# Will this change to a Trainium2 kernel pass its check?

The kernel runs 3 model parts in a row (nomic, lumina, bloom560) on the 8 cores of one Trainium2 chip. It is written with Tile and Bass and kept as a source tree under src/, which a build step joins into one file. The check builds it, runs it in the instruction-level simulator with the race detector on, and compares the outputs with a reference. The source before the change passes.

## The change

~~~diff
--- a/src/lumina/ffn.py
+++ b/src/lumina/ffn.py
@@ -43,12 +43,13 @@
         k.free[bank] = act.do([done], nc.scalar.copy, part[:, :, o : o + 2, :].rearrange("p r o j -> p o r j"), src)
         next(side, None)
     k.t[f"l_hid_free{q % 2}"] = done
-def rows(k, q, by_pe=False):
+def rows(k, q, pe_bank=None):
     nc, pe, act, dve = k.nc, k.pe, k.act, k.dve
-    parts, yT, x = k.at(f"l_sum{q}"), k.at("l_yT"), k.at("l_res")[:, :, 32 * q : 32 * q + 32]
-    if by_pe:
-        total = k.bank(3)[:, 0:384]
-        pe.wait(k.free[3])
+    parts, yT, x = k.at(f"l_sum{q}"), k.at(f"l_yT{q % 2}"), k.at("l_res")[:, :, 32 * q : 32 * q + 32]
+    bank = pe_bank or 3
+    if pe_bank:
+        total = k.bank(bank)[:, 0:384]
+        pe.wait(k.free[bank])
         for r in range(8):
             inst = nc.tensor.matmul(total, k.ident, parts[:, r, :], start=r == 0, stop=r == 7)
         done = pe.tick(inst)
@@ -62,16 +63,17 @@
             done = dve.do([dve.now], nc.vector.tensor_tensor, s[:, n, :], s[:, n, :], s[:, m, :], ADD)
             yield
     gate = mod(k, 5).unsqueeze(2).to_broadcast([128, KB, 32])
-    k.free[3] = done = dve.do([done, k.free[3]], nc.vector.tensor_tensor, k.at("l_y")[:], total.rearrange("p (b j) -> p b j", b=KB), gate, MUL)
+    k.free[bank] = done = dve.do([done, k.free[bank], k.t.get(f"l_y{q % 2}")], nc.vector.tensor_tensor, k.at(f"l_y{q % 2}")[:], total.rearrange("p (b j) -> p b j", b=KB), gate, MUL)
     yield
-    ready = dve.do([done], nc.vector.tensor_tensor, yT[:], k.at("l_y")[:], x, ADD)
+    ready = k.t[f"l_y{q % 2}"] = dve.do([done, k.t.get(f"l_yT{q % 2}")], nc.vector.tensor_tensor, yT[:], k.at(f"l_y{q % 2}")[:], x, ADD)
     yield
     for half in range(2):
         yield
-        ps = k.bank(3, BF)[0:32, 0:768]
-        pe.wait(ready, k.free[3])
+        ps = k.bank(bank, BF)[0:32, 0:768]
+        pe.wait(ready, k.free[bank])
         for i in range(6):
             inst = nc.tensor.transpose(ps[:, 128 * i : 128 * i + 128], yT[:, 6 * half + i, :], k.ident)
         lane, copy = (act, nc.scalar.copy) if half else (dve, nc.vector.tensor_copy)
-        ready = k.free[3] = lane.do([pe.tick(inst)], copy, k.at(f"l_rows{q}")[:, 768 * half : 768 * half + 768], ps)
+        k.t[f"l_yT{q % 2}"] = pe.tick(inst)
+        ready = k.free[bank] = lane.do([k.t[f"l_yT{q % 2}"]], copy, k.at(f"l_rows{q}")[:, 768 * half : 768 * half + 768], ps)
 
--- a/src/lumina/plan.py
+++ b/src/lumina/plan.py
@@ -25,7 +25,7 @@
     over = {**pack(tail["l_tanh0"].at, ("l_mT", (128, KB, OWN), BF), ("l_sq", (128, KB, OWN), BF)), **pack(tail["l_h0"].at, ("l_xb", (128, KB, OWN), BF))}
     assert tail["l_hid1"].end <= attn["b_keys"].at and tail["l_res"].end <= at
     down = pack(attn["b_keys"].at, *((f"l_part{i}", (128, 8, KB, 32), BF) for i in range(2)))
-    last = pack(tail["l_c"].at, ("l_y", (128, KB, 32), F32), ("l_yT", (128, KB, 32), BF))
+    last = pack(tail["l_c"].at, ("l_y0", (128, KB, 32), F32), ("l_y1", (128, KB, 32), F32), ("l_yT0", (128, KB, 32), BF), ("l_yT1", (128, KB, 32), BF))
     sums = pack(tail["l_hid1"].end, ("l_s", (128, 4, KB * 32), F32))
     return {**front, **attn, **tail, **over, **down, **last, **sums}
 def loads_mod(ins):
--- a/src/schedule.py
+++ b/src/schedule.py
@@ -105,7 +105,7 @@
     ex.send("sum2", flat(k.at("l_part0")))
     ex.send_to_first({"y1_0": k.at("l_rows0")[:]})
     with section(k, "lumina_ffn3"):
-        side = both(l_ffn.rows(k, 1), after(12, l_ffn.rows(k, 2)), after(9, b_ffn.steps(k)))
+        side = both(l_ffn.rows(k, 1), after(9, b_ffn.steps(k)))
         l_ffn.hidden(k, 3, side)
         l_ffn.down(k, 3, side)
     ex.send("sum3", flat(k.at("l_part1")))
@@ -113,11 +113,11 @@
         for _ in side:
             pass
     ex.send("b_parts", k.at("b_part")[:])
-    ex.send_to_first({f"y1_{q}": k.at(f"l_rows{q}")[:] for q in (1, 2)}, lambda: [store_y1(k, ex, q) for q in range(3)])
+    ex.send_to_first({"y1_1": k.at("l_rows1")[:]}, lambda: [store_y1(k, ex, q) for q in range(2)])
     with section(k, "lumina_rows3"):
-        for _ in l_ffn.rows(k, 3, by_pe=True):
+        for _ in both(l_ffn.rows(k, 2, 2), l_ffn.rows(k, 3, 3)):
             pass
-    ex.send_to_first({"y1_3": k.at("l_rows3")[:]}, lambda: store_y1(k, ex, 3))
+    ex.send_to_first({f"y1_{q}": k.at(f"l_rows{q}")[:] for q in (2, 3)}, lambda: [store_y1(k, ex, q) for q in (2, 3)])
     with section(k, "bloom_final"):
         final.run(k)
     k.nc.scalar.dma_start(k.outs[2][:, :], k.at("b_y2")[:])
~~~

## Review

The diff moves rows 2 and 3 of src/schedule.py into one interleaved section and changes which y1 rows each send carries. This look reads the lines around those hunks: what runs before lumina_ffn3, what do both and after do, and which sends lie between the row steps?

~~~text
$ cat -n src/schedule.py | sed -n '66,130p'
66	    with section(k, "lumina_oproj"):
67	        setup.run(k, 1)
68	        l_oproj.run(k)
69	    for q in range(4):
70	        with section(k, f"lumina_h{q}"):
71	            l_oproj.quarter(k, q)
72	        ex.send(f"h2_{q}", k.at(f"l_h{q}")[:].rearrange("p b j -> p (b j)"))
73	    ex.send("x16", k.at("b_x16")[:].rearrange("p b t -> p (b t)"))
74	    with section(k, "bloom_keys"):
75	        cache.keys(k, range(8, 16), 2, act_only=True)
76	        warm(k, 4, 8)
77	def after(n, side):
78	    for _ in range(n):
79	        yield
80	    yield from side
81	def both(*sides):
82	    while [side for side in sides if next(side, side) is not side]:
83	        yield
84	def lumina_ffn_and_bloom(k, ex):
85	    with section(k, "lumina_ffn0"):
86	        l_ffn.take(k)
87	        side = first.steps(k)
88	        l_ffn.hidden(k, 0, side)
89	        l_ffn.down(k, 0, side)
90	    ex.send("b_part0", k.at("b_part0")[:].rearrange("p b t -> p (b t)"))
91	    ex.send("sum0", flat(k.at("l_part0")))
92	    side = after(8, b_attend.steps(k))
93	    with section(k, "lumina_ffn1"):
94	        l_ffn.hidden(k, 1, side)
95	        l_ffn.down(k, 1, side)
96	    ex.send("sum1", flat(k.at("l_part1")))
97	    ex.next_group()
98	    with section(k, "lumina_ffn2"):
99	        rows = l_ffn.rows(k, 0)
100	        l_ffn.hidden(k, 2, both(side, rows))
101	        l_ffn.down(k, 2, both(side, rows))
102	        for _ in both(side, rows):
103	            pass
104	    ex.send("b_mix", k.at("b_mix")[:])
105	    ex.send("sum2", flat(k.at("l_part0")))
106	    ex.send_to_first({"y1_0": k.at("l_rows0")[:]})
107	    with section(k, "lumina_ffn3"):
108	        side = both(l_ffn.rows(k, 1), after(12, l_ffn.rows(k, 2)), after(9, b_ffn.steps(k)))
109	        l_ffn.hidden(k, 3, side)
110	        l_ffn.down(k, 3, side)
111	    ex.send("sum3", flat(k.at("l_part1")))
112	    with section(k, "bloom_parts"):
113	        for _ in side:
114	            pass
115	    ex.send("b_parts", k.at("b_part")[:])
116	    ex.send_to_first({f"y1_{q}": k.at(f"l_rows{q}")[:] for q in (1, 2)}, lambda: [store_y1(k, ex, q) for q in range(3)])
117	    with section(k, "lumina_rows3"):
118	        for _ in l_ffn.rows(k, 3, by_pe=True):
119	            pass
120	    ex.send_to_first({"y1_3": k.at("l_rows3")[:]}, lambda: store_y1(k, ex, 3))
121	    with section(k, "bloom_final"):
122	        final.run(k)
123	    k.nc.scalar.dma_start(k.outs[2][:, :], k.at("b_y2")[:])
124	    for q in range(4):
125	        k.nc.scalar.dma_start(quarter(k, q)[0], k.at(f"l_rows{q}")[:])
126	def flat(part):
127	    return part[:].rearrange("p r b j -> p r (b j)")
128	def quarter(k, q):
129	    return k.outs[1][:, :].rearrange("(h r j) c -> h r j c", h=2, r=8)[q // 2, :, q % 2 * 32 : q % 2 * 32 + 32, :]
130	def store_y1(k, ex, q):
~~~

Lines 81-83 of src/schedule.py advance each generator once per round, so the two last row generators will alternate; lines 112-114 drain the old side work before b_parts at line 115. Hazards to settle are the l_y and l_yT placement, bank 2, per-quarter waits, and the send grouping. From the ffn.py hunk: which banks and waits do hidden, down and rows use?

~~~text
$ cat -n src/lumina/ffn.py | sed -n '1,78p'
1	from src.common.names import ADD, BF, MUL, TANH
2	from src.lumina.config import FB, KB
3	from src.lumina.mod import mod
4	def take(k):
5	    units = {n: [k.stream.take(f"l_{n}", *([None] if n == "down" else [])) for _ in range(3)] for n in ("gate", "up", "down")}
6	    k.t["l_units"] = units
7	    k.t["l_gate"], k.t["l_up"] = (lambda b, f, n=n: units[n][b // 4][:, b % 4, f * 128 : f * 128 + 128] for n in ("gate", "up"))
8	    k.t["l_down"] = lambda b, o: units["down"][o // 4][:, b, o % 4 * 128 : o % 4 * 128 + 128]
9	def hidden(k, q, side):
10	    nc, pe, act, dve = k.nc, k.pe, k.act, k.dve
11	    x, hid = k.at(f"l_h2_{q}")[:].rearrange("p r (b j) -> p b r j", b=KB), k.at(f"l_hid{q % 2}")
12	    act_free = k.t.get(f"l_hid_free{q % 2}")
13	    for f in range(FB):
14	        i = f % 2
15	        banks, done = (4 + i, 6 + i), []
16	        tanh, silu = k.at(f"l_tanh{i}"), k.at(f"l_silu{i}")
17	        for bank, w in zip(banks, (k.t["l_gate"], k.t["l_up"])):
18	            ps = k.bank(bank)[:, 0:256]
19	            pe.wait(k.free[bank])
20	            for b in range(KB):
21	                inst = nc.tensor.matmul(ps, w(b, f), x[:, b], start=b == 0, stop=b == KB - 1)
22	            done.append(pe.tick(inst))
23	            if bank == banks[0]:
24	                t = act.do([done[0], k.t.get(f"l_tanh{i}")], nc.scalar.activation, tanh[:], ps, TANH, scale=0.5)
25	                s = k.free[bank] = k.t[f"l_tanh{i}"] = dve.do([t], nc.vector.scalar_tensor_tensor, silu[:], tanh[:], 1.0, ps, ADD, MUL)
26	            next(side, None)
27	        if (q, f) == (3, FB - 1):
28	            for unit in k.t["l_units"]["gate"] + k.t["l_units"]["up"]:
29	                k.stream.release(unit, done[1])
30	        k.free[banks[1]] = k.t["l_hid"] = dve.do([s, done[1], act_free], nc.vector.scalar_tensor_tensor, hid[:, f, :], silu[:], 0.5, ps, MUL, MUL)
31	def down(k, q, side):
32	    nc, pe, act = k.nc, k.pe, k.act
33	    part, hid = k.at(f"l_part{q % 2}"), k.at(f"l_hid{q % 2}")
34	    pe.wait(k.t["l_hid"], *(unit.ready for unit in k.t["l_units"]["down"]))
35	    for o in range(0, KB, 2):
36	        bank = 4 + o // 2 % 4
37	        pe.wait(k.free[bank])
38	        for i in range(2):
39	            for b in range(FB):
40	                inst = nc.tensor.matmul(k.bank(bank)[:, 256 * i : 256 * i + 256], k.t["l_down"](b, o + i), hid[:, b, :], start=b == 0, stop=b == FB - 1)
41	        done = pe.tick(inst)
42	        src = k.bank(bank).rearrange("p (o r j) -> p o r j", o=2, r=8)
43	        k.free[bank] = act.do([done], nc.scalar.copy, part[:, :, o : o + 2, :].rearrange("p r o j -> p o r j"), src)
44	        next(side, None)
45	    k.t[f"l_hid_free{q % 2}"] = done
46	def rows(k, q, by_pe=False):
47	    nc, pe, act, dve = k.nc, k.pe, k.act, k.dve
48	    parts, yT, x = k.at(f"l_sum{q}"), k.at("l_yT"), k.at("l_res")[:, :, 32 * q : 32 * q + 32]
49	    if by_pe:
50	        total = k.bank(3)[:, 0:384]
51	        pe.wait(k.free[3])
52	        for r in range(8):
53	            inst = nc.tensor.matmul(total, k.ident, parts[:, r, :], start=r == 0, stop=r == 7)
54	        done = pe.tick(inst)
55	    else:
56	        s = k.at("l_s")
57	        total = s[:, 0, :]
58	        for n in range(4):
59	            dve.do([], nc.vector.tensor_tensor, s[:, n, :], parts[:, n, :], parts[:, n + 4, :], ADD)
60	            yield
61	        for n, m in ((0, 2), (1, 3), (0, 1)):
62	            done = dve.do([dve.now], nc.vector.tensor_tensor, s[:, n, :], s[:, n, :], s[:, m, :], ADD)
63	            yield
64	    gate = mod(k, 5).unsqueeze(2).to_broadcast([128, KB, 32])
65	    k.free[3] = done = dve.do([done, k.free[3]], nc.vector.tensor_tensor, k.at("l_y")[:], total.rearrange("p (b j) -> p b j", b=KB), gate, MUL)
66	    yield
67	    ready = dve.do([done], nc.vector.tensor_tensor, yT[:], k.at("l_y")[:], x, ADD)
68	    yield
69	    for half in range(2):
70	        yield
71	        ps = k.bank(3, BF)[0:32, 0:768]
72	        pe.wait(ready, k.free[3])
73	        for i in range(6):
74	            inst = nc.tensor.transpose(ps[:, 128 * i : 128 * i + 128], yT[:, 6 * half + i, :], k.ident)
75	        lane, copy = (act, nc.scalar.copy) if half else (dve, nc.vector.tensor_copy)
76	        ready = k.free[3] = lane.do([pe.tick(inst)], copy, k.at(f"l_rows{q}")[:, 768 * half : 768 * half + 768], ps)
~~~

The row generators alternate by lines 81-83 of src/schedule.py, and the plan.py hunk enlarges the group that starts at l_c from two tiles to four. Which tiles follow l_c, at what sizes, and which of them are still live during the row steps?

~~~text
$ cat -n src/lumina/plan.py | sed -n '1,60p'
1	from src.common.arena import end, pack
2	from src.common.names import BF, F32
3	from src.common.stream import matrix
4	from src.lumina.config import KB, KT, OWN
5	def persist(at):
6	    return pack(
7	        at, ("l_cond", (128, 2, 12), F32), ("l_c12", (128, 12), BF), ("l_own", (128, 9), F32), ("l_mod", (128, 8, 9), F32), ("l_scale", (128, 2, 12), F32),
8	        ("l_shift", (128, 12), BF), ("l_xT", (128, 6, OWN), BF), ("l_ln", (128, OWN), F32), ("l_r", (128, OWN), F32),
9	    )
10	def folded(at):
11	    return pack(at, ("l_w", (128, 6, 576), BF), ("l_wt", (128, 576), F32), ("l_bias", (128, 576), BF), ("l_ones", (128, 128), BF))
12	def work(heads, at):
13	    front = pack(
14	        at, ("l_c6", (128, 6, OWN), F32), ("l_sq6", (128, 6, OWN), BF), ("l_z", (128, 6, OWN), BF),
15	        ("l_cos", (128, KT, 32), BF), ("l_sin", (128, KT, 32), BF), ("l_gain", (128, 2, 64), BF), ("l_tabs", (128, 2, 2, KT, 64), BF),
16	        *((f"l_{n}{i}", s, t) for i in range(2) for n, s, t in (
17	            ("raw", (128, 6, 64), BF), ("ra", (128, 6, 64), BF), ("rb", (128, 6, 64), BF), ("rot", (128, 6, 64), BF),
18	            ("sqh", (128, 6, 64), BF), ("ss", (128, 6), F32), ("lnh", (128, 6), F32), ("rs", (128, 6), F32))),
19	    )
20	    attn = pack(at, ("l_pT0", (128, KT, 512), BF), ("l_pT1", (128, KT, 512), BF), ("b_keys", (128, 16, 2, 4, 64), BF))
21	    tail = pack(
22	        heads, ("l_res", (128, KB, OWN), F32), *((f"l_h{q}", (128, KB, 32), BF) for q in range(4)), ("l_c", (128, KB, OWN), F32),
23	        *((f"l_{n}{i}", (128, 256), F32) for i in range(2) for n in ("tanh", "silu")), *((f"l_hid{i}", (128, 4, 256), BF) for i in range(2)),
24	    )
25	    over = {**pack(tail["l_tanh0"].at, ("l_mT", (128, KB, OWN), BF), ("l_sq", (128, KB, OWN), BF)), **pack(tail["l_h0"].at, ("l_xb", (128, KB, OWN), BF))}
26	    assert tail["l_hid1"].end <= attn["b_keys"].at and tail["l_res"].end <= at
27	    down = pack(attn["b_keys"].at, *((f"l_part{i}", (128, 8, KB, 32), BF) for i in range(2)))
28	    last = pack(tail["l_c"].at, ("l_y", (128, KB, 32), F32), ("l_yT", (128, KB, 32), BF))
29	    sums = pack(tail["l_hid1"].end, ("l_s", (128, 4, KB * 32), F32))
30	    return {**front, **attn, **tail, **over, **down, **last, **sums}
31	def loads_mod(ins):
32	    w = ins["lumina_w_mod"]
33	    return [("l_wmod", (128, 4, 384), [(0, w[u * 512 : u * 512 + 512, c * 384 : c * 384 + 384])]) for c in range(3) for u in range(3)]
34	def loads(ins):
35	    qkv = []
36	    for u in range(4):
37	        rows = slice(u * 384, u * 384 + 384)
38	        qkv.append(("l_qkv", (128, 3, 576), [(192 * i, ins[f"lumina_w_{n}"][rows, :]) for i, n in enumerate("kqv")]))
39	    ffn = [unit for n in ("gate", "up", "down") for unit in matrix(f"l_{n}", ins[f"lumina_w_{n}"], 4, 512)]
40	    return qkv, matrix("l_o", ins["lumina_w_o"], 4, 512), ffn
~~~

The send_to_first calls at lines 116 and 120 of src/schedule.py change their contents, and their callbacks call store_y1, defined at line 130. Where are send_to_first, next_group, store_y1 and the y1 buffers defined and used?

~~~text
$ grep -rnE 'send_to_first|next_group|store_y1|y1_|l_rows|l_yT|l_y\b|"l_c"' src
src/schedule.py:58:    ex.send_to_first({"y0": k.at("n_y0")[:].rearrange("p h c -> p (h c)")}, lambda: store_y0(k, ex))
src/schedule.py:59:    ex.next_group()
src/schedule.py:97:    ex.next_group()
src/schedule.py:106:    ex.send_to_first({"y1_0": k.at("l_rows0")[:]})
src/schedule.py:116:    ex.send_to_first({f"y1_{q}": k.at(f"l_rows{q}")[:] for q in (1, 2)}, lambda: [store_y1(k, ex, q) for q in range(3)])
src/schedule.py:120:    ex.send_to_first({"y1_3": k.at("l_rows3")[:]}, lambda: store_y1(k, ex, 3))
src/schedule.py:125:        k.nc.scalar.dma_start(quarter(k, q)[0], k.at(f"l_rows{q}")[:])
src/schedule.py:130:def store_y1(k, ex, q):
src/schedule.py:131:    k.nc.sync.dma_start(quarter(k, q)[1:], ex.outs[f"y1_{q}"].rearrange("(r j) c -> r j c", r=8)[1:])
src/schedule.py:145:    dram = {name: nc.dram_tensor(name, [n, 1536], BF) for name, n in (("y0_rows", 640), *((f"y1_rows{q}", 256) for q in range(4)))}
src/schedule.py:150:        ex.next_group()
src/common/plan.py:11:    over = pack(end(kept), ("l_sum0", (128, 8, 384), BF), ("l_rows0", (32, 1536), BF))
src/common/plan.py:28:    rows = {f"l_rows{q}": Buffer(recv2[n].at, [32, 1536], BF) for q, n in ((1, "l_mix"), (2, "b_px"), (3, "b_x16s"))}
src/common/exchange.py:14:     **{f"y1_{q}": (f"y1_rows{q}", FIRST) for q in range(4)}},
src/common/exchange.py:19:    def next_group(self):
src/common/exchange.py:30:    def send_to_first(self, sources, store=None):
src/lumina/plan.py:22:        heads, ("l_res", (128, KB, OWN), F32), *((f"l_h{q}", (128, KB, 32), BF) for q in range(4)), ("l_c", (128, KB, OWN), F32),
src/lumina/plan.py:28:    last = pack(tail["l_c"].at, ("l_y", (128, KB, 32), F32), ("l_yT", (128, KB, 32), BF))
src/lumina/ffn.py:48:    parts, yT, x = k.at(f"l_sum{q}"), k.at("l_yT"), k.at("l_res")[:, :, 32 * q : 32 * q + 32]
src/lumina/ffn.py:65:    k.free[3] = done = dve.do([done, k.free[3]], nc.vector.tensor_tensor, k.at("l_y")[:], total.rearrange("p (b j) -> p b j", b=KB), gate, MUL)
src/lumina/ffn.py:67:    ready = dve.do([done], nc.vector.tensor_tensor, yT[:], k.at("l_y")[:], x, ADD)
src/lumina/ffn.py:76:        ready = k.free[3] = lane.do([pe.tick(inst)], copy, k.at(f"l_rows{q}")[:, 768 * half : 768 * half + 768], ps)
src/lumina/oproj.py:29:    norm = Norm(k, x, k.at("l_c"), k.at("l_sq"), k.at("l_ln")[:], k.at("l_r")[:], KB, OWN, 3, EPS, (6, 7))
src/lumina/oproj.py:50:    c = k.at("l_c")[:, :, cols]
~~~

In src/lumina/ffn.py hidden and down rotate banks 4 to 7, and rows keeps waits through k.free. The l_c group in src/lumina/plan.py grows to four tiles. The grep places l_rows2 and l_rows3 on received tiles, and l_rows1 on l_mix, in src/common/plan.py. Where do l_sum2, l_rows2 and the b_parts receive area lie, and can the later row step 2 read l_sum2 after it is reused?

~~~text
$ cat -n src/common/plan.py | sed -n '1,60p'
1	from src.bloom import plan as bloom
2	from src.common.arena import SLAB, Buffer, end, pack
3	from src.common.names import BF, F32
4	from src.lumina import plan as lumina
5	from src.nomic import plan as nomic
6	SLOTS, KEPT = 28, range(10, 21)
7	def whole():
8	    const = pack(0, ("ident", (128, 128), BF), ("ones", (128, 128), BF), ("rows", (128, 128), BF), ("table", (128, 128), F32), ("eps", (128, 2), F32))
9	    kept = lumina.persist(end(const))
10	    folded = lumina.folded(end(kept))
11	    over = pack(end(kept), ("l_sum0", (128, 8, 384), BF), ("l_rows0", (32, 1536), BF))
12	    recv1 = pack(end(folded), ("l_zs", (128, 8, 768), BF), ("n_recv", (96, 8, 160), BF))
13	    recv2 = pack(
14	        end(folded), ("b_x16s", (128, 8, 128), F32), ("b_px", (128, 8, 128), F32), ("b_every", (128, 8, 16), BF), ("l_mix", (128, 8, 192), BF), ("b_parts", (128, 8, 128), F32),
15	    )
16	    heads = pack(
17	        max(end(recv1), end(recv2)), ("qT", (128, 3, 1024), BF), ("kT", (128, 3, 1280), BF), ("v", (128, 10, 3, 65), BF),
18	        *((f"{n}{i}", s, t) for i in range(2) for n, s, t in (("part", (128, 4, 3), F32), ("negm", (128, 4), BF), ("recip", (128, 4), F32))),
19	    )
20	    ring = pack(SLAB - SLOTS * 4096, *((f"ring{i}", (128, 2048), BF) for i in range(SLOTS)))
21	    first = nomic.work(end(heads))
22	    second = lumina.work(heads["qT"].at, end(heads))
23	    low = bloom.persist(end(second))
24	    third = {**bloom.work(end(low))}
25	    sum1 = pack(end(third), ("l_sum1", (128, 8, 384), BF))
26	    h = pack(ring[f"ring{KEPT.stop}"].at, ("l_recv", (128, 8, 192), BF), *((f"l_h2_{q}", (128, 8, 384), BF) for q in range(4)))
27	    n_w = {"n_w": Buffer(folded["l_w"].at, [128, 3, 6, 192], BF)}
28	    rows = {f"l_rows{q}": Buffer(recv2[n].at, [32, 1536], BF) for q, n in ((1, "l_mix"), (2, "b_px"), (3, "b_x16s"))}
29	    late = {f"l_sum{q}": Buffer(h[f"l_h2_{q - 2}"].at, [128, 8, 384], BF) for q in (2, 3)}
30	    assert end(over) <= end(folded) and end(first) <= ring["ring0"].at and end(h) <= SLAB
31	    assert end(sum1) <= ring[f"ring{KEPT.start}"].at, f"{end(sum1)} past slot {KEPT.start} at {ring[f'ring{KEPT.start}'].at}"
32	    parts = [const, kept, folded, over, recv1, recv2, heads, first, second, low, third, sum1, ring, h, late, n_w, rows]
33	    out = {name: b for part in parts for name, b in part.items()}
34	    assert sum(map(len, parts)) == len(out), "two buffers of one name"
35	    return out
36	def loads(ins):
37	    n_o, n_ffn = nomic.loads(ins)
38	    l_qkv, l_o, l_ffn = lumina.loads(ins)
39	    return lumina.loads_mod(ins) + n_o + n_ffn[:18] + l_qkv + n_ffn[18:], l_o + l_ffn + bloom.loads(ins)
~~~

The grep pointed to send_to_first at line 30 and the y1 entries at line 14 of src/common/exchange.py. How are groups, semaphore counts, waits and the order of sends and stores kept, and does any of it depend on which y1 rows share a send?

~~~text
$ cat -n src/common/exchange.py | sed -n '1,80p'
1	from contextlib import ExitStack
2	from concourse.libnrt import PhysicalAddress, get_dma_mask_from_physical, logical_to_physical_core_id
3	from concourse.mybir import EngineType
4	CORES = 8
5	ARMS = 256
6	ALL = [list(range(CORES))]
7	GATHER, SCATTER = ("R p c -> S p R c", "repeat"), ("R p s f -> s p R f", "rearrange")
8	FIRST = ("to core 0", None)
9	GROUPS = (
10	    {"mod": ("l_mod", GATHER), "n_mix": ("n_recv", SCATTER), "z": ("l_zs", GATHER), "y0": ("y0_rows", FIRST)},
11	    {"l_mix": ("l_recv", SCATTER), "x16": ("b_x16s", GATHER), **{f"h2_{q}": (f"l_h2_{q}", GATHER) for q in range(4)},
12	     "b_part0": ("b_px", GATHER), "sum0": ("l_sum0", SCATTER), "sum1": ("l_sum1", SCATTER)},
13	    {"b_mix": ("b_every", GATHER), "b_parts": ("b_parts", GATHER), "sum2": ("l_sum2", SCATTER), "sum3": ("l_sum3", SCATTER),
14	     **{f"y1_{q}": (f"y1_rows{q}", FIRST) for q in range(4)}},
15	)
16	class Exchange:
17	    def __init__(self, k, dram):
18	        self.k, self.dram, self.stack, self.group = k, dram, ExitStack(), -1
19	    def next_group(self):
20	        self.stack.close()
21	        self.group += 1
22	        self.transfers = GROUPS[self.group]
23	        self.outs = {name: self.dram[buf][:, :] if buf in self.dram else self.k.at(buf)[:] for name, (buf, _) in self.transfers.items()}
24	        self.cc = self.stack.enter_context(self.k.tc.collective(replica_groups=ALL, shared_outs=list(self.outs.values()), sems=len(self.outs)))
25	    def send(self, name, src):
26	        pattern, form = self.transfers[name][1]
27	        out, sem = self._out_and_sem(name)
28	        inc = self.cc.remote_dma_broadcast_einops(out, src, remote_sem=sem, **{form: pattern})
29	        self.cc.wait_inc(sem, inc, acquire=[out])
30	    def send_to_first(self, sources, store=None):
31	        for arm in self.k.tc.SwitchCoreId([EngineType.Pool, EngineType.SP], n=ARMS):
32	            rank = arm.logical % CORES
33	            for name, src in sources.items():
34	                (out, sem), n, to = self._out_and_sem(name), src.shape[0], _address(arm, 0)
35	                if rank == 0:
36	                    self.cc.wait_inc(sem, sum(_mask(arm, r).bit_count() for r in range(1, CORES)), acquire=[out])
37	                else:
38	                    self.cc.remote_dma(out[n * rank : n * rank + n, :], src, remote_sem=sem, pid=to.pnc, routing_id=to.rid, dma_engine_mask=_mask(arm, rank))
39	            if rank == 0 and store:
40	                store()
41	    def _out_and_sem(self, name):
42	        return self.outs[name], self.cc.sems[list(self.transfers).index(name)]
43	    def close(self):
44	        self.stack.close()
45	def _physical(arm, rank):
46	    return logical_to_physical_core_id(arm.logical - arm.logical % CORES + rank, int(arm) // 128)
47	def _address(arm, rank):
48	    return PhysicalAddress.from_phys(_physical(arm, rank))
49	def _mask(arm, rank):
50	    return get_dma_mask_from_physical(_physical(arm, rank), _physical(arm, 0))
~~~

In src/common/plan.py, l_sum2 lies on l_h2_0 and l_rows2 on b_px, both apart from b_parts; src/common/exchange.py keeps one semaphore per name, so regrouping leaves counts alone. Still open are bank 2 and the section waits that let PE read l_sum2 late. Where are section, free and bank defined, and who uses bank 2?

~~~text
$ grep -rnE 'def section|free\b|\.bank\(|def bank|free\[|b_px|b_x16s|def warm|tile_critical' src
src/bloom/first.py:9:    ps = [k.bank(i)[:, 0:64].rearrange("p (f t) -> p f t", f=FB) for i in range(2)]
src/bloom/first.py:11:        pe.wait(k.free[i])
src/bloom/first.py:20:    silu = k.free[0] = dve.do([tanh], nc.vector.scalar_tensor_tensor, s, t, 1.0, ps[0], ADD, MUL)
src/bloom/first.py:21:    hid = k.free[1] = dve.do([silu], nc.vector.scalar_tensor_tensor, k.at("b_hid")[:], s, 0.5, ps[1], MUL, MUL)
src/bloom/first.py:23:    out = k.bank(2)[:, 0:128].rearrange("p (b t) -> p b t", b=KB)
src/bloom/first.py:24:    pe.wait(hid, k.free[2], *(unit.ready for unit in k.t["l_units"]["down"][:2]))
src/bloom/first.py:30:    k.free[2] = dve.do([pe.tick(inst)], nc.vector.tensor_copy, k.at("b_part0")[:], out)
src/bloom/first.py:34:    done = dve.do([], nc.vector.tensor_reduce, flat, k.at("b_px")[:].rearrange("p r c -> p c r"), X, ADD)
src/bloom/first.py:37:    res = k.at("b_x16s")[:, 0, :].rearrange("p (b t) -> p b t", b=KB)
src/bloom/final.py:9:    ps = k.bank(0, BF)[0:16, 0:1024]
src/bloom/final.py:10:    pe.wait(done, k.free[0])
src/bloom/final.py:13:    k.free[0] = dve.do([pe.tick(inst)], nc.vector.tensor_copy, k.at("b_y2")[:], ps)
src/bloom/setup.py:16:    ps = k.bank(bank)[0:32, 0:1]
src/bloom/setup.py:17:    done = pe.do([picked, k.t["b_small"], k.free[bank]], nc.tensor.matmul, ps, sel[:], k.at("b_slope")[:], start=True, stop=True)
src/bloom/setup.py:18:    k.free[bank] = done = dve.do([done], nc.vector.tensor_scalar, neg[:], ps, -1.0, None, MUL)
src/bloom/ffn.py:6:    ps = k.bank(bank)[:, 0 : nb * 16].rearrange("p (b t) -> p b t", b=nb)
src/bloom/ffn.py:7:    k.pe.wait(k.free[bank], *ready)
src/bloom/ffn.py:25:    k.free[0] = done = dve.do([done], nc.vector.tensor_tensor, x1[:], y, k.at("b_x")[:], ADD)
src/bloom/ffn.py:36:    k.free[1] = done = dve.do([done], nc.vector.tensor_tensor, pre, u, k.vec("bloom560_b_up").unsqueeze(2).to_broadcast([128, 4, 16]), ADD)
src/bloom/ffn.py:48:    k.free[0] = k.dve.do([done], k.nc.vector.tensor_copy, k.at("b_part")[:].rearrange("p (b t) -> p b t", b=KB), y)
src/bloom/cache.py:17:        ps = k.bank(at, BF)[:, 0:512].rearrange("p (j c) -> p j c", j=4)
src/bloom/cache.py:18:        pe.wait(k.free[at], k.t["b_keys"])
src/bloom/cache.py:24:        k.free[at] = lane.do([done], copy, k.at("b_kT")[:, b, :, :], ps)
src/bloom/attend.py:8:    acc = k.bank(0)[:, 0:32].rearrange("p (n t) -> p n t", n=2)
src/bloom/attend.py:9:    pe.wait(hT, k.free[0])
src/bloom/attend.py:19:    k.t["b_q"] = k.free[0] = dve.do([], nc.vector.tensor_scalar, k.at("b_kn")[:], acc[:, 1, :], k.vec("bloom560_b_k"), None, ADD)
src/bloom/attend.py:21:    acc = k.bank(1)[0:32, 0:128]
src/bloom/attend.py:22:    pe.do([k.free[1], k.t["b_small"], wide], nc.tensor.matmul, acc, k.ones[0:1, 0:32], k.at("b_bv")[:], start=True, stop=False)
src/bloom/attend.py:27:    k.t["b_vn"] = k.free[1] = act.do([done], nc.scalar.copy, k.at("b_vn")[:], acc)
src/bloom/attend.py:31:    s, sn = k.bank(2)[0:32, :], k.bank(1)[0:32, 0:1]
src/bloom/attend.py:32:    pe.wait(k.t["b_q"], k.free[2], k.free[1])
src/bloom/attend.py:42:    k.free[2] = k.free[1] = done = dve.do([], nc.vector.tensor_scalar, sc[:, 512:513], sn, 0.125, None, MUL)
src/bloom/attend.py:52:    tp = k.bank(0, BF)[:, 0:128].rearrange("p (j r) -> p j r", j=4)
src/bloom/attend.py:53:    pe.wait(k.t["b_pn"], k.free[0])
src/bloom/attend.py:56:    k.free[0] = turned = act.do([pe.tick(inst)], nc.scalar.copy, pT[:], tp)
src/bloom/attend.py:60:    o = k.bank(1)[:, 0:32]
src/bloom/attend.py:61:    pe.do([diag, k.t["b_vn"], k.free[1]], nc.tensor.matmul, o, k.at("b_vn")[:], k.at("b_diag")[:], start=True, stop=False, skip_group_check=True)
src/bloom/attend.py:71:        k.free[1] = dve.do([], nc.vector.tensor_copy, k.at("b_mix")[rows, :], o[rows, h::2])
src/common/norm.py:7:        self.sum, self.var = (k.bank(b)[:, 0:width] for b in banks)
src/common/norm.py:10:        k.pe.wait(ticket, k.free[self.banks[0]] if b == 0 else None)
(156 lines in all)
~~~

l_sum2 on l_h2_0 lies in the group that starts at ring slot 21 in src/common/plan.py line 26. Which slots may the stream refill, and where is KEPT used, so that a later read of l_sum2 can be judged?

~~~text
$ grep -rnE 'KEPT|SLOTS|class Section|class Stream|Lane|def do\b|def do\(|def tick|def wait|l_sum|acquire|release' src
src/bloom/ffn.py:17:        w.release(done)
src/bloom/attend.py:14:    k.stream.release(qk, done)
src/bloom/attend.py:26:    k.stream.release(wv, done)
src/common/core.py:3:from src.common.lanes import Lane
src/common/core.py:4:from src.common.plan import KEPT, SLOTS
src/common/core.py:13:            Lane(tc, e, n) for e, n in ((nc.tensor, "pe"), (nc.scalar, "act"), (nc.vector, "dve"), (nc.gpsimd, "pool"), (nc.sync, "sp"))
src/common/core.py:17:        self.stream = Stream(self, SLOTS, KEPT)
src/common/stream.py:10:class Stream:
src/common/stream.py:48:    def release(self, unit, ticket):
src/common/lanes.py:1:class Lane:
src/common/lanes.py:5:    def tick(self, inst):
src/common/lanes.py:9:    def wait(self, *tickets):
src/common/lanes.py:15:    def do(self, tickets, call, *args, **kw):
src/common/lanes.py:24:    def tick(self, inst):
src/common/swiglu.py:28:                    weights.release(k.pe.tick(inst))
src/common/plan.py:6:SLOTS, KEPT = 28, range(10, 21)
src/common/plan.py:11:    over = pack(end(kept), ("l_sum0", (128, 8, 384), BF), ("l_rows0", (32, 1536), BF))
src/common/plan.py:20:    ring = pack(SLAB - SLOTS * 4096, *((f"ring{i}", (128, 2048), BF) for i in range(SLOTS)))
src/common/plan.py:25:    sum1 = pack(end(third), ("l_sum1", (128, 8, 384), BF))
src/common/plan.py:26:    h = pack(ring[f"ring{KEPT.stop}"].at, ("l_recv", (128, 8, 192), BF), *((f"l_h2_{q}", (128, 8, 384), BF) for q in range(4)))
src/common/plan.py:29:    late = {f"l_sum{q}": Buffer(h[f"l_h2_{q - 2}"].at, [128, 8, 384], BF) for q in (2, 3)}
src/common/plan.py:31:    assert end(sum1) <= ring[f"ring{KEPT.start}"].at, f"{end(sum1)} past slot {KEPT.start} at {ring[f'ring{KEPT.start}'].at}"
src/common/linear.py:10:    def release(self, ticket):
src/common/linear.py:12:            self.k.stream.release(unit, ticket)
src/common/exchange.py:12:     "b_part0": ("b_px", GATHER), "sum0": ("l_sum0", SCATTER), "sum1": ("l_sum1", SCATTER)},
src/common/exchange.py:13:    {"b_mix": ("b_every", GATHER), "b_parts": ("b_parts", GATHER), "sum2": ("l_sum2", SCATTER), "sum3": ("l_sum3", SCATTER),
src/common/exchange.py:29:        self.cc.wait_inc(sem, inc, acquire=[out])
src/common/exchange.py:36:                    self.cc.wait_inc(sem, sum(_mask(arm, r).bit_count() for r in range(1, CORES)), acquire=[out])
src/nomic/ffn.py:27:            w.release(done)
src/nomic/oproj.py:18:            w.release(done)
src/lumina/mod.py:21:            k.stream.release(unit, done)
src/lumina/fold.py:35:        k.stream.release(unit, done)
src/lumina/ffn.py:29:                k.stream.release(unit, done[1])
src/lumina/ffn.py:48:    parts, yT, x = k.at(f"l_sum{q}"), k.at("l_yT"), k.at("l_res")[:, :, 32 * q : 32 * q + 32]
src/lumina/oproj.py:38:            w.release(done)
~~~

The bank list shows bank 2 in src/bloom/first.py and src/bloom/attend.py with k.free[2] set after reads, though only 40 of 156 lines were shown and src/bloom/ffn.py line 6 leaves its bank open. Line 17 of src/common/core.py builds the stream. How do bank, free, section and the section boundary order lanes against collectives?

~~~text
$ cat -n src/common/core.py | sed -n '1,75p'
1	from src.common import consts
2	from src.common.arena import Arena
3	from src.common.lanes import Lane
4	from src.common.plan import KEPT, SLOTS
5	from src.common.stream import Stream
6	class Core:
7	    EXP_LN = "natural_log_exp_and_others"
8	    def __init__(self, tc, ins, outs, base, plan):
9	        nc = tc.nc
10	        self.tc, self.nc, self.ins, self.outs = tc, nc, ins, outs
11	        self.mark = tc.alloc_semaphore("mark")
12	        self.pe, self.act, self.dve, self.pool, self.sp = (
13	            Lane(tc, e, n) for e, n in ((nc.tensor, "pe"), (nc.scalar, "act"), (nc.vector, "dve"), (nc.gpsimd, "pool"), (nc.sync, "sp"))
14	        )
15	        self.arena = Arena(nc, base, plan)
16	        self.at, self.bank, self.free = self.arena.at, self.arena.bank, self.arena.bank_free
17	        self.stream = Stream(self, SLOTS, KEPT)
18	        self.t = {}
19	    @property
20	    def ident(self):
21	        return self.at("ident")[:]
22	    @property
23	    def ones(self):
24	        return self.at("ones")[:]
25	    @property
26	    def eps(self):
27	        return {e: self.at("eps")[:, i : i + 1] for i, e in enumerate((1e-5, 1e-6))}
28	    def vec(self, name):
29	        return consts.vec(self, name)
~~~

Tickets passed to wait and do decide whether PE, DVE and ACT are ordered in the alternating row steps, and the grep pointed to the Lane class here. How are semaphores incremented and waited, and can two outstanding tickets be confused?

~~~text
$ cat -n src/common/lanes.py | sed -n '1,50p'
1	class Lane:
2	    def __init__(self, tc, engine, name):
3	        self.engine, self.name = engine, name
4	        self.sem, self.count, self.seen = tc.alloc_semaphore(name), 0, {}
5	    def tick(self, inst):
6	        inst.then_inc(self.sem, 1)
7	        self.count += 1
8	        return self, self.count
9	    def wait(self, *tickets):
10	        for ticket in tickets:
11	            source, count = ticket or (self, 0)
12	            if self.seen.get(source.name, 0) < count:
13	                self.engine.wait_ge(source.sem, count)
14	                self.seen[source.name] = count
15	    def do(self, tickets, call, *args, **kw):
16	        self.wait(*tickets)
17	        return self.tick(call(*args, **kw))
18	    @property
19	    def now(self):
20	        return self, self.count
21	class Load:
22	    def __init__(self, tc, name):
23	        self.sem, self.name, self.count = tc.alloc_semaphore(name), name, 0
24	    def tick(self, inst):
25	        inst.then_inc(self.sem, 16)
26	        self.count += 16
27	        return self, self.count
~~~

Bank use in the side work of lumina_ffn3 was not decided by the shortened grep: src/bloom/ffn.py line 6 takes a bank as an argument. Which banks do its steps use, which of their waits lie between row steps, and does bank 2 stay free for row step 2?

~~~text
$ cat -n src/bloom/ffn.py | sed -n '1,50p'
1	from src.bloom.config import KB
2	from src.bloom.norm import norm
3	from src.common.linear import Weights, project
4	from src.common.names import ADD, BF, MUL, TANH
5	def product(k, name, units, bank, rhs, nk, nb, ready):
6	    ps = k.bank(bank)[:, 0 : nb * 16].rearrange("p (b t) -> p b t", b=nb)
7	    k.pe.wait(k.free[bank], *ready)
8	    per = nb // units
9	    for u in range(units):
10	        w = Weights(k, name, 1, nk, per * 128)
11	        w.take()
12	        for i in range(per):
13	            inst = project(k, ps[:, u * per + i, :], w, i * 128, rhs, nk)
14	            if nk * (i + 1) == 16 and i + 1 < per:
15	                yield
16	        done = k.pe.tick(inst)
17	        w.release(done)
18	        if u + 1 < units:
19	            yield
20	    k.t[name] = ps, done
21	def oproj(k):
22	    nc, dve = k.nc, k.dve
23	    yield from product(k, "b_o", 4, 0, lambda i: k.at("b_every")[:, i, :], 8, KB, [])
24	    (y, done), x1 = k.t["b_o"], k.at("b_x1")
25	    k.free[0] = done = dve.do([done], nc.vector.tensor_tensor, x1[:], y, k.at("b_x")[:], ADD)
26	    done = dve.do([done], nc.vector.tensor_tensor, x1[:], x1[:], k.vec("bloom560_b_o").unsqueeze(2).to_broadcast([128, KB, 16]), ADD)
27	    cast = k.act.do([done], nc.scalar.copy, k.at("b_xb")[:], x1[:])
28	    yield
29	    yield
30	    yield from norm(k, x1, k.at("b_xb"), cast, "g_m", "b_m")
31	def hidden(k):
32	    nc, dve, act = k.nc, k.dve, k.act
33	    yield from product(k, "b_up", 2, 1, lambda i: k.at("b_hT")[:, i, :], 8, 4, [k.t["b_hT"]])
34	    u, done = k.t["b_up"]
35	    pre, cube, t = (k.at(n)[:] for n in ("b_pre", "b_cube", "b_tanh"))
36	    k.free[1] = done = dve.do([done], nc.vector.tensor_tensor, pre, u, k.vec("bloom560_b_up").unsqueeze(2).to_broadcast([128, 4, 16]), ADD)
37	    done = dve.do([done], nc.vector.tensor_tensor, cube, pre, pre, MUL)
38	    done = dve.do([done], nc.vector.tensor_scalar, cube, cube, 0.044715, 1.0, MUL, ADD)
39	    done = dve.do([done], nc.vector.tensor_tensor, cube, cube, pre, MUL)
40	    done = act.do([done], nc.scalar.activation, t, cube, TANH, scale=0.7978845608028654)
41	    done = dve.do([done], nc.vector.scalar_tensor_tensor, t, t, 1.0, pre, ADD, MUL)
42	    k.t["b_hid"] = dve.do([done], nc.vector.tensor_scalar, k.at("b_hid")[:], t, 0.5, None, MUL)
43	    yield
44	    yield
45	def down(k):
46	    yield from product(k, "b_down", 2, 0, lambda i: k.at("b_hid")[:, i, :], 4, KB, [k.t["b_hid"]])
47	    y, done = k.t["b_down"]
48	    k.free[0] = k.dve.do([done], k.nc.vector.tensor_copy, k.at("b_part")[:].rearrange("p (b t) -> p b t", b=KB), y)
49	def steps(k):
50	    yield from oproj(k)
~~~

Steps in src/bloom/ffn.py use banks 0 and 1, but line 30 calls a norm whose banks are unseen; Lane waits use monotonic counts with a semaphore for each engine, and src/common/core.py did not show section. Which bank does that norm use and free, and what bounds a section against the collectives and the lanes?

~~~text
$ grep -rnE 'def section|critical|k\.mark|bank_free|[^_]norm\(|Norm\(|free\[(self|bank|b|2|3|5)\b|banks\b|wait_inc|contextmanager|all_engine|barrier' src
src/bloom/first.py:24:    pe.wait(hid, k.free[2], *(unit.ready for unit in k.t["l_units"]["down"][:2]))
src/bloom/first.py:30:    k.free[2] = dve.do([pe.tick(inst)], nc.vector.tensor_copy, k.at("b_part0")[:], out)
src/bloom/norm.py:4:def norm(k, x, xb, ready, gain, bias):
src/bloom/norm.py:7:    n = Norm(k, x, k.at("b_c"), k.at("b_sq"), k.at("b_ln")[:], k.at("b_r")[:], KB, 16, KB, EPS, (1, 2))
src/bloom/setup.py:17:    done = pe.do([picked, k.t["b_small"], k.free[bank]], nc.tensor.matmul, ps, sel[:], k.at("b_slope")[:], start=True, stop=True)
src/bloom/setup.py:18:    k.free[bank] = done = dve.do([done], nc.vector.tensor_scalar, neg[:], ps, -1.0, None, MUL)
src/bloom/ffn.py:7:    k.pe.wait(k.free[bank], *ready)
src/bloom/ffn.py:30:    yield from norm(k, x1, k.at("b_xb"), cast, "g_m", "b_m")
src/bloom/attend.py:32:    pe.wait(k.t["b_q"], k.free[2], k.free[1])
src/bloom/attend.py:42:    k.free[2] = k.free[1] = done = dve.do([], nc.vector.tensor_scalar, sc[:, 512:513], sn, 0.125, None, MUL)
src/bloom/attend.py:75:    yield from norm(k, k.at("b_x"), k.at("b_x"), ready, "g_a", "b_a")
src/common/norm.py:3:    def __init__(self, k, x, c, sq, ln, r, nb, width, group, eps, banks):
src/common/norm.py:6:        self.banks = banks
src/common/norm.py:7:        self.sum, self.var = (k.bank(b)[:, 0:width] for b in banks)
src/common/norm.py:10:        k.pe.wait(ticket, k.free[self.banks[0]] if b == 0 else None)
src/common/norm.py:21:        k.free[self.banks[0]] = self.centered[b]
src/common/norm.py:24:        k.pe.wait(self.squared[b], k.free[self.banks[1]] if b == 0 else None)
src/common/norm.py:36:        k.free[self.banks[1]] = done
src/common/warm.py:3:    k.pe.wait(k.t["const"], k.free[bank])
src/common/section.py:1:from contextlib import contextmanager
src/common/section.py:2:@contextmanager
src/common/section.py:3:def section(k, name):
src/common/section.py:5:    with k.tc.tile_critical(name=name, done=done):
src/common/section.py:9:        k.nc.gpsimd.nop().then_inc(k.mark, 1)
src/common/section.py:10:        done[k.mark, 1] = [t[:] for t in k.arena.used.values()]
src/common/arena.py:24:        self.psum = [nc.alloc_psum_tensor(f"banks{i}", [128, 1024], F32) for i in range(0, 8, 2)]
src/common/arena.py:25:        self.bank_free = [None] * 8
src/common/arena.py:33:        self.used[f"banks{i // 2}"] = self.psum[i // 2]
src/common/core.py:16:        self.at, self.bank, self.free = self.arena.at, self.arena.bank, self.arena.bank_free
src/common/swiglu.py:16:            k.pe.wait(k.free[bank])
src/common/attn.py:23:                pe.wait(self.free[bank])
src/common/attn.py:26:                self.free[bank] = dve.tick(self.nc.vector.tensor_reduce(part[:, t - t0, j : j + 1], self.bank(bank)[:, 0:w], X, MAX))
src/common/attn.py:35:        pe.wait(self.free[bank], self.maxed[i])
src/common/attn.py:40:        self.free[bank] = self.rows = act.tick(self.nc.scalar.copy(self.b["qT"][64:65, h, t0 * 128 : t1 * 128], self.bank(bank)[64:65, 0 : (t1 - t0) * 128]))
src/common/attn.py:47:        pe.wait(self.free[bank])
src/common/attn.py:50:        self.exped[i] = self.free[bank] = act.tick(self.nc.scalar.activation(self.b["pT"][i % 2][:, b, 0:w], self.bank(bank)[:, 0:w], EXP, scale=0.125))
src/common/attn.py:56:        pe.wait(self.free[bank], self.exped[i])
src/common/attn.py:67:        self.free[bank] = dve.tick(self.nc.vector.tensor_tensor(self.b["mix"][:, t0:t1, h * 64 : h * 64 + 64], out[:, :, 0:64], recip[:, 0:n].unsqueeze(2).to_broadcast([128, n, 64]), MUL))
src/common/consts.py:31:    pe.wait(k.t["rows"], k.t["const"], k.free[bank])
src/common/consts.py:33:    k.free[bank] = k.t["table"] = dve.tick(nc.vector.tensor_copy(k.at("table")[:, 0:ROWS], ps))
(78 lines in all)
~~~

The norm in src/bloom/norm.py line 7 takes banks 1 and 2, and src/common/norm.py lines 21 and 36 record both as free; section uses tile_critical and a Pool mark covering the used tensors, though its whole body was not shown. No opened hazard was found to fire. Does the check agree that the changed kernel passes?

## Verdict

1. The change moves row step 2 beside step 3, gives it bank 2, doubles l_y and l_yT, and sends y1_2 with y1_3.
2. Placement: l_c spans 12*128*4 = 6144 bytes for each partition. The four tiles need 2*1536 + 2*768 = 4608, so they end before l_tanh0.
3. Reuse: before, the multiply into l_y of steps 1 to 3 waited on k.free[3], left by the last copy of the step before. Now steps 2 and 3 use different parities; reuse by steps 0/2 and 1/3 waits on k.t for l_y and l_yT, whose tickets are the add and the last transposes.
4. Bank 2: the norm of the b_ffn side work uses banks 1 and 2 (bloom/norm.py 7) and frees both (common/norm.py 21, 36). Lines 112-114 of schedule.py drain that work, and rows waits on k.free[2]. Each eight-matmul sum has no yield inside.
5. Late read: l_sum2 lies on l_h2_0 above ring20, while b_parts lies in recv2; l_rows2 lies on b_px, 3072 of its 4096 bytes in each of the first 32 partitions. No later receive listed in GROUPS targets them.
6. Semaphores: exchange.py 24 and 42 keep one for each name, so regrouping changes no count. Each store follows the wait for its name.
7. Open but light: the body of section and the last readers of l_c were not read in full. Step 3 already read a received sum in the same section. The weightiest risk, bank 2, is closed, so the kernel likely passes.

Forecast: passes.

## The check

~~~text
tile_stack_nomic_lumina_bloom560.py: 45 modules, 1607 lines
Relative error of output 0 in the simulator: 3.199e-03
Relative error of output 1 in the simulator: 3.839e-03
Relative error of output 2 in the simulator: 5.302e-03
1 passed
~~~

## What the pass rests on

The check passed with relative errors of 3.199e-03, 3.839e-03 and 5.302e-03, which agrees with the verdict but does not show why. Steps 2 and 3 alternate, and each has its own l_yT from its add to its transposes. Does the check fail when both parities use l_yT0 while the waits stay as they are?

The separate l_yT0 and l_yT1 guard the sum of one quarter until PE has transposed it. Lines 81-83 of src/schedule.py make the code emit the add of step 2 and then the add of step 3 before the transposes of step 2. With one tile, the step 3 add waits on the parity 1 ticket of step 1, and PE waits on the add of step 2, so nothing orders the step 3 write against the first half of the step 2 transposes. The race detector should report it.

~~~diff
--- a/src/lumina/ffn.py
+++ b/src/lumina/ffn.py
@@ -45,7 +45,7 @@
     k.t[f"l_hid_free{q % 2}"] = done
 def rows(k, q, pe_bank=None):
     nc, pe, act, dve = k.nc, k.pe, k.act, k.dve
-    parts, yT, x = k.at(f"l_sum{q}"), k.at(f"l_yT{q % 2}"), k.at("l_res")[:, :, 32 * q : 32 * q + 32]
+    parts, yT, x = k.at(f"l_sum{q}"), k.at("l_yT0"), k.at("l_res")[:, :, 32 * q : 32 * q + 32]
     bank = pe_bank or 3
     if pe_bank:
         total = k.bank(bank)[:, 0:384]
~~~

Data race in the simulator: a RaceCondition on l_yT0 between the DVE add of row step 3 and a PE transpose of row step 2, in the section lumina_rows3.

~~~text
tile_stack_nomic_lumina_bloom560.py: 45 modules, 1607 lines
E   concourse.bass_interp.WorkerRaceCondition: Worker process crashed during simulation: 1 (exit code 1), 2 (exit code 1), 3 (exit code 1), 4 (exit code 1), 5 (exit code 1), 6 (exit code 1), 7 (exit code 1), 8 (exit code 1)
E   Worker 1 raised bass_rust.RaceCondition: Single-core race (core 0)
E   WRITE(timed_kernel/l_yT0_5246) without proper synchronization with prior op READ(timed_kernel/l_yT0_5246) which is PE instruction #2972, but this WRITE is only synchronized with PE instructions through #2971.
E   Prior Instruction I-6673 :  PE Matmult wait:S[dve]>=466 out=[dt.bfloat16@banks2_set:[[2048, 32], [1, 128]]] in=[dt.bfloat16@timed_kernel/ident_135_set:[[128, 128], [1, 128]], dt.bfloat16@timed_kernel/l_yT0_5246_set:[[384, 128], [1, 32]]] start_tensor_calc=True stop_tensor_calc=True is_transpose=True tile_size=(128, 32) tile_position=(0, 0)  layer=timed_kernel
E   Current Instruction I-6671 : DVE TensorTensor wait:S[dve]>=465 out=[dt.bfloat16@timed_kernel/l_yT0_5246_set:[[384, 128], [1, 384]]] in=[dt.float32@timed_kernel/l_y1_6010_set:[[384, 128], [1, 384]], dt.float32@timed_kernel/l_res_4129_set+96:[[1536, 128], [128, 12], [1, 32]]] op=AluOpType.add  update:S[dve]++1 layer=timed_kernel
E   Prior READ AP: PhysicalAccessPattern(ap=[[384, 128], [1, 32]], offset=0, dtype=dt.bfloat16, dynamic_ap_info=None, memref='timed_kernel/l_yT0_5246', memsetref='timed_kernel/l_yT0_5246_set', shape_register=None, bass_ap=None)
E   Current WRITE AP: PhysicalAccessPattern(ap=[[384, 128], [1, 384]], offset=0, dtype=dt.bfloat16, dynamic_ap_info=None, memref='timed_kernel/l_yT0_5246', memsetref='timed_kernel/l_yT0_5246_set', shape_register=None, bass_ap=None)
E   Shadow view of prior READ:2499
E   Shadow view of current WRITE:2389
E   Prior Instruction Traceback:
E     File "test_sim_stack_nomic_lumina_bloom560.py", line 1161, in test_tile_stack_nomic_lumina_bloom560
E       _rtest()
E     File "test_sim_stack_nomic_lumina_bloom560.py", line 867, in test_tile_stack_nomic_lumina_bloom560
E       _ret = tile_stack_nomic_lumina_bloom560_kernel(tc, ins, outs)
E     File "src/main.py:8, in tile_stack_nomic_lumina_bloom560_kernel
E       schedule__run(tc, ins, outs)
E     File "src/schedule.py:153, in schedule__run
E       schedule__lumina_ffn_and_bloom(k, ex)
E     File "src/schedule.py:118, in schedule__lumina_ffn_and_bloom
E       for _ in schedule__both(lumina_ffn__rows(k, 2, 2), lumina_ffn__rows(k, 3, 3)):
E     File "src/schedule.py:82, in schedule__both
E       while [side for side in sides if next(side, side) is not side]:
E     File "src/lumina/ffn.py:75, in lumina_ffn__rows
E       inst = nc.tensor.transpose(ps[:, 128 * i : 128 * i + 128], yT[:, 6 * half + i, :], k.ident)
E   Current Instruction Traceback:
E     File "test_sim_stack_nomic_lumina_bloom560.py", line 1161, in test_tile_stack_nomic_lumina_bloom560
E       _rtest()
E     File "test_sim_stack_nomic_lumina_bloom560.py", line 867, in test_tile_stack_nomic_lumina_bloom560
E       _ret = tile_stack_nomic_lumina_bloom560_kernel(tc, ins, outs)
E     File "src/main.py:8, in tile_stack_nomic_lumina_bloom560_kernel
E       schedule__run(tc, ins, outs)
E     File "src/schedule.py:153, in schedule__run
E       schedule__lumina_ffn_and_bloom(k, ex)
E     File "src/schedule.py:118, in schedule__lumina_ffn_and_bloom
E       for _ in schedule__both(lumina_ffn__rows(k, 2, 2), lumina_ffn__rows(k, 3, 3)):
E     File "src/schedule.py:82, in schedule__both
E       while [side for side in sides if next(side, side) is not side]:
E     File "src/lumina/ffn.py:68, in lumina_ffn__rows
E       ready = k.t[f"l_y{q % 2}"] = dve.do([done, k.t.get(f"l_yT{q % 2}")], nc.vector.tensor_tensor, yT[:], k.at(f"l_y{q % 2}")[:], x, common_names__ADD)
E     File "src/common/lanes.py:17, in do
E       return self.tick(call(*args, **kw))
E   caused by RuntimeError: in instruction I-6671: OpDebugInfo(OpDebugInfoData { op_name: None, tensorizer_id: None, filename: Some("tile_stack_nomic_lumina_bloom560.py"), lineno: Some(63), bass_funcname: Some("common_lanes__Lane.do"), kernel_name: Some("test_tile_stack_nomic_lumina_bloom560:timed_kernel"), 
E   (The other workers' errors are in this exception's `raised`, and on stderr.)
1 failed
~~~

## Why

In the changed kernel, both() in src/schedule.py alternates row steps 2 and 3, so the code emits the DVE add of step 3 before the PE transposes of step 2. Step 2 uses l_yT0 and step 3 uses l_yT1, so that add does not overwrite what those transposes read. The changed kernel passed. With l_yT0 serving both parities and the waits left as they were, the run ended in a RaceCondition between the step 3 add in src/lumina/ffn.py and a step 2 transpose. The runs do not isolate bank 2, the split of l_y, the new k.t waits or the regrouped sends. In these versions, an l_yT tile held where its next add was ordered after the transposes of its previous content, and failed where alternating steps shared it without that order.

Read before the verdict: src/schedule.py:66-130, src/lumina/ffn.py:1-78, src/lumina/plan.py:1-60, src/common/plan.py:1-60, src/common/exchange.py:1-80, src/common/core.py:1-75, src/common/lanes.py:1-50, src/bloom/ffn.py:1-50.
